# Will this change to a Trainium2 kernel pass its check?

The kernel runs 3 model parts in a row (persimmon, moonl, qwen317) on the 8 cores of one Trainium2 chip. It is written with Tile and Bass and kept as a source tree under src/, which a build step joins into one file. The check builds it, runs it in the instruction-level simulator with the race detector on, and compares the outputs with a reference. The source before the change passes.

## The change

~~~diff
--- a/src/moonl/down.py
+++ b/src/moonl/down.py
@@ -32,7 +32,7 @@
 def run(ctx, plan, squares, normed, send):
     plan.arrived = {i: ctx.tile("m_arrived", [P, c.WIDTH], BF) for i in ORDER}
     plan.y = ctx.tile("m_y1", [c.MY_TOKENS, c.WIDTH], BF)
-    pipe, ring, sums = Pipeline(ctx, "m_down"), Banks(ctx, "m_down", range(6)), Banks(ctx, "m_sum", [6, 7])
+    pipe, ring, sums = Pipeline(ctx, "m_down"), Banks(ctx, "m_down", range(6)), Banks(ctx, "m_sum", [6])
     def scatter(ex, i, part):
         ex.scatter(plan.arrived[i][:], part[:], "R (S j) f -> S (R j) f", j=OWN)
     first, *rest = ORDER
--- a/src/schedule.py
+++ b/src/schedule.py
@@ -82,11 +82,12 @@
     exchange.publish(ctx, 0, plan.y0[:], p.TILES, plan.hg_arrived)
     ctx.stage()
     ctx.const.log_and_exp(ctx)
-    sums = m_down.run(ctx, plan, lambda a: take.squares(ctx, after, plan.y, a), lambda: take.normed(ctx, after, plan.y),
-                      lambda: take.send(ctx, after))
+    def normed():
+        take.normed(ctx, after, plan.y)
+        for quarter in (2, 3):
+            q_loads.turn_keys(ctx, after, quarter, keys[quarter], Banks(ctx, "kT", [7]))
+    sums = m_down.run(ctx, plan, lambda a: take.squares(ctx, after, plan.y, a), normed, lambda: take.send(ctx, after))
     ctx.stage()
-    for quarter in (2, 3):
-        q_loads.turn_keys(ctx, after, quarter, keys[quarter], ring)
     return sums
 def qwen(ctx, before, plan, sums):
     with ctx.tc.manual_schedule(engines=ENGINES):
~~~

## Review

The diff moves the turning of key quarters 2 and 3 into normed() and shrinks the m_sum ring to bank 6, with a new kT ring on bank 7. Starting from the second hunk: what stands around these lines in src/schedule.py, and which ring did the old loop use?

~~~text
$ cat -n src/schedule.py | sed -n '50,125p'
50	        m_loads.o(ctx, plan, a - 1)
51	    if a == 1:
52	        m_loads.turn_lift(ctx, plan)
53	def moonl_begins(ctx, before, plan, a):
54	    plan.y0 = before.y
55	    if a < latent.CHUNKS:
56	        latent.squares(ctx, plan, a)
57	    if a == latent.CHUNKS - 1:
58	        latent.norm(ctx, plan)
59	def moonl(ctx, plan, after, finish_before):
60	    latent.turn_own(ctx, plan)
61	    latent.project(ctx, plan)
62	    query.run(ctx, plan)
63	    finish_before()
64	    ctx.stream.hold(plan.lat_arrived)
65	    keys = [q_loads.keys(ctx, quarter) for quarter in range(4)]
66	    m_loads.mlp(ctx, plan)
67	    q_loads.weights(ctx, after)
68	    latent.turn_all(ctx, plan)
69	    m_attention.run(ctx, plan)
70	    m_attention.lift(ctx, plan)
71	    ctx.stage()
72	    m_oproj.run(ctx, plan)
73	    ctx.stage()
74	    ring = Banks(ctx, "kT", [2, 3])
75	    for quarter in (0, 1):
76	        q_loads.turn_keys(ctx, after, quarter, keys[quarter], ring)
77	    ctx.stage()
78	    q_loads.gain(ctx, after)
79	    ctx.stream.hold(plan.hg_arrived)
80	    q_loads.values(ctx, after)
81	    m_up.run(ctx, plan)
82	    exchange.publish(ctx, 0, plan.y0[:], p.TILES, plan.hg_arrived)
83	    ctx.stage()
84	    ctx.const.log_and_exp(ctx)
85	    sums = m_down.run(ctx, plan, lambda a: take.squares(ctx, after, plan.y, a), lambda: take.normed(ctx, after, plan.y),
86	                      lambda: take.send(ctx, after))
87	    ctx.stage()
88	    for quarter in (2, 3):
89	        q_loads.turn_keys(ctx, after, quarter, keys[quarter], ring)
90	    return sums
91	def qwen(ctx, before, plan, sums):
92	    with ctx.tc.manual_schedule(engines=ENGINES):
93	        out.begin(ctx, plan, before.y)
94	        take.copies(ctx, plan)
95	        ps = q_heads.project(ctx, plan)
96	        sums[0]()
97	        q_heads.norm_and_turn(ctx, plan, ps)
98	        sums[1]()
99	        s = q_attention.scores(ctx, plan)
100	        sums[2]()
101	        q_attention.softmax(ctx, plan, s)
102	        q_attention.mix(ctx, plan)
103	        out.send(ctx, plan)
104	        warm.pe(ctx, 14, plan.w_o[:, 0, :512])
105	        out.store(ctx, plan)
106	    exchange.publish(ctx, 1, before.y[:], m.TILES, plan.arrived)
107	def run(ctx):
108	    first, second = Persimmon(), Moonl()
109	    finish, third = persimmon(ctx, first, second)
110	    sums = moonl(ctx, second, third, finish)
111	    qwen(ctx, second, third, sums)
~~~

Lines 74-76 and 88-89 show the old ring kT on banks 2 and 3 serving all four quarters, the last two after m_down.run and a ctx.stage(). Next, from the call m_down.run in the diff: where does src/moonl/down.py call normed and send, and what is allocated and pending on sums there?

~~~text
$ cat -n src/moonl/down.py | sed -n '1,75p'
1	from src.common.arena import Banks
2	from src.common.exchange import Exchange
3	from src.common.pipeline import Pipeline
4	from src.common.types import ALU, BF, ENGINES, F32, OWN, P
5	from src.moonl import config as c
6	ORDER = (4, 0, 1, 2, 3)
7	def tile(ctx, plan, i, pipe, ring):
8	    nc, part, banks = ctx.nc, ctx.tile("m_part", [P, c.WIDTH], BF), [ring.next([P, 512], F32) for _ in range(c.WIDTH // 512)]
9	    with pipe.section() as s:
10	        for a, y in enumerate(banks):
11	            cols = slice(512 * a, 512 * a + 512)
12	            for k in range(c.HT):
13	                last = nc.tensor.matmul(y[:], plan.hid[:, k, i].rearrange("p r j -> p (r j)"), plan.w_down[:, k, cols],
14	                                        start=k == 0, stop=k == c.HT - 1)
15	            engine = ("act", "dve")[(a + i) % 2]
16	            s.wait(engine, "full", s.add("full", last))
17	            s.add(engine, nc.scalar.mul(part[:, cols], y[:], 0.5) if engine == "act" else nc.vector.tensor_scalar_mul(part[:, cols], y[:], 0.5))
18	        s.finish([plan.hid, plan.w_down], "full")
19	        s.finish([part, *banks], "act", "dve")
20	    return part
21	def collect(ctx, plan, tiles, ring, chunks=range(c.WIDTH // 512), done=None):
22	    n = c.MY_TOKENS
23	    lo, hi = OWN * min(tiles), OWN * (max(tiles) + 1)
24	    for a in (512 * k for k in chunks):
25	        y = ring.next([n, 512], F32)
26	        for t, i in enumerate(tiles):
27	            ctx.nc.tensor.matmul(y[:], ctx.const.pick_i[:, i, :n], plan.arrived[i][:, a : a + 512], start=t == 0,
28	                                 stop=t == len(tiles) - 1)
29	        ctx.nc.vector.tensor_tensor(plan.y[lo:hi, a : a + 512], y[lo:hi, :], plan.x3[lo:hi, a : a + 512], ALU.add)
30	        if done:
31	            done(a // 512)
32	def run(ctx, plan, squares, normed, send):
33	    plan.arrived = {i: ctx.tile("m_arrived", [P, c.WIDTH], BF) for i in ORDER}
34	    plan.y = ctx.tile("m_y1", [c.MY_TOKENS, c.WIDTH], BF)
35	    pipe, ring, sums = Pipeline(ctx, "m_down"), Banks(ctx, "m_down", range(6)), Banks(ctx, "m_sum", [6, 7])
36	    def scatter(ex, i, part):
37	        ex.scatter(plan.arrived[i][:], part[:], "R (S j) f -> S (R j) f", j=OWN)
38	    first, *rest = ORDER
39	    with ctx.tc.manual_schedule(engines=ENGINES):
40	        with Exchange(ctx, [plan.arrived[first][:]], "m_first") as ex:
41	            scatter(ex, first, tile(ctx, plan, first, pipe, ring))
42	        parts = [tile(ctx, plan, rest[0], pipe, ring)]
43	        collect(ctx, plan, [first], sums, done=squares)
44	        normed()
45	        parts.append(tile(ctx, plan, rest[1], pipe, ring))
46	        send()
47	        with Exchange(ctx, [plan.arrived[i][:] for i in rest], "m_down") as ex:
48	            for n, i in enumerate(rest):
49	                scatter(ex, i, parts[n] if n < 2 else tile(ctx, plan, i, pipe, ring))
50	    return [lambda k=k: collect(ctx, plan, rest, sums, (k,)) for k in range(c.WIDTH // 512)]
~~~

Lines 39-50 show normed() called inside manual_schedule, between collect over m_sum and the second part; the lambdas of line 50 reuse sums inside qwen. Hazards so far: bank 7 sharing, one-bank m_sum order, key turning now in manual program order. From Banks, imported at line 1: how does a ring name, place and release its tiles?

~~~text
$ cat -n src/common/arena.py | sed -n '1,60p'
1	from contextlib import ExitStack
2	from src.common.places import PLACES, SBUF_KB
3	KB = 1024
4	BANK = 2 * KB
5	SIZE = {"bfloat16": 2, "float32": 4}
6	class Arena:
7	    def __init__(self, tc):
8	        self.stack, self.count, self.turns = ExitStack(), 0, {}
9	        self.sb = self.stack.enter_context(tc.sbuf_pool(name="arena", bufs=1))
10	        self.ps = self.stack.enter_context(tc.psum_pool(name="banks", bufs=1))
11	    def _tag(self, name):
12	        self.count += 1
13	        return f"{name}_{self.count}"
14	    def tile(self, name, shape, dtype):
15	        size, *slots = PLACES[name]
16	        turn = self.turns[name] = self.turns.get(name, -1) + 1
17	        offset, need = int(slots[turn % len(slots)] * KB), SIZE[dtype.name]
18	        for n in shape[1:]:
19	            need *= n
20	        assert need <= size * KB and offset + need <= SBUF_KB * KB and offset % 32 == 0, (name, need, size, offset)
21	        return self.sb.tile(shape, dtype, name=name, tag=self._tag(name), offset=offset)
22	    def bank(self, name, shape, dtype, bank):
23	        return self.ps.tile(shape, dtype, name=name, tag=self._tag(name), offset=bank * BANK)
24	    def close(self):
25	        self.stack.close()
26	class Banks:
27	    def __init__(self, ctx, name, banks):
28	        self.mem, self.name, self.banks, self.turn = ctx.mem, name, list(banks), 0
29	    def next(self, shape, dtype):
30	        bank = self.banks[self.turn % len(self.banks)]
31	        self.turn += 1
32	        return self.mem.bank(self.name, shape, dtype, bank)
~~~

From the diff's other names: which lines over src define and call turn_keys, kT tiles, keys, Banks and the manual or automatic schedule?

~~~text
$ grep -rnE 'turn_keys|Banks\(|manual_schedule|"kT|\.keys|\.kT|def normed|def stage|PSUM' src
src/qwen317/attention.py:7:    ps = Banks(ctx, "q_qT", [5]).next([P, c.ROWS], BF)
src/qwen317/attention.py:11:    s = Banks(ctx, "q_s", [6]).next([c.ROWS, c.PAST], F32)
src/qwen317/attention.py:14:        nc.tensor.matmul(s[32 * g : 32 * g + 32, :], qm[:, b, :], plan.kT[b // 8][:, b % 8, :], start=b < c.GROUPS,
src/qwen317/attention.py:33:    ps, pT = Banks(ctx, "q_pT", [7]).next([P, c.ST, c.ROWS], BF), ctx.tile("q_pT", [P, c.ST, c.ROWS], BF)
src/qwen317/attention.py:37:    out = Banks(ctx, "q_mix", [5]).next([P, 2, c.BATCH], F32)
src/qwen317/loads.py:22:def turn_keys(ctx, plan, quarter, k_past, ring):
src/qwen317/loads.py:24:        plan.kT = [ctx.tile("q_kT", [P, 8, c.PAST], BF) for _ in range(2)]
src/qwen317/loads.py:31:        evac.copy(ctx, plan.kT[quarter // 2][:, at : at + 2, :], ps[:])
src/qwen317/take.py:11:def normed(ctx, plan, y1):
src/qwen317/take.py:21:    spread, ps = plan.n[OWN, :].rearrange("t (p k) -> t k p", k=c.KT), Banks(ctx, "q_hT", [7]).next([P, c.KT, c.BATCH], BF)
src/qwen317/heads.py:6:    ps = Banks(ctx, "q_qkv", [4]).next([c.ROWS, 4, c.HEAD], F32)
src/qwen317/out.py:7:    plan.part_ps, plan.parts = Banks(ctx, "q_o", [3]).next([P, 512], F32), ctx.tile("q_arrived", [P, CORES, 512], BF)
src/qwen317/out.py:23:    y = Banks(ctx, "q_y2", [0]).next([P, 512], F32)
src/moonl/latent.py:22:    turn.with_gain(ctx, Banks(ctx, "m_turn", [6, 7]), plan.n1, lambda k: plan.h[:, k, :], "moonl_g_a")
src/moonl/latent.py:25:    ps = Banks(ctx, "m_kv", [0]).next([n, c.LAT + c.ROT], F32)
src/moonl/latent.py:39:    plan.latT, ring = ctx.tile("m_latT", [P, c.LT + 1, c.TOKENS], BF), Banks(ctx, "m_latT", [6, 7])
src/moonl/down.py:35:    pipe, ring, sums = Pipeline(ctx, "m_down"), Banks(ctx, "m_down", range(6)), Banks(ctx, "m_sum", [6, 7])
src/moonl/down.py:39:    with ctx.tc.manual_schedule(engines=ENGINES):
src/moonl/query.py:7:    plan.qT, ring = ctx.tile("m_qT", [P, c.HEADS, n], BF), Banks(ctx, "m_q", [4, 5])
src/moonl/query.py:16:    rot, ring = ctx.tile("m_rot", [n, c.HEADS, c.ROT], BF), Banks(ctx, "m_rot", [1, 2])
src/moonl/query.py:26:    ps = Banks(ctx, "m_rotT", [3]).next([P, c.PAIRS, n], BF)
src/moonl/query.py:32:    plan.qL, ring = ctx.tile("m_qL", [P, c.LT, c.TILES, 2, c.PAIRS, 16], BF), Banks(ctx, "m_qL", [0, 1, 2, 4, 5])
src/moonl/up.py:9:    ring = Banks(ctx, "m_gu", range(2, 2 + RING))
src/moonl/attention.py:33:    one_bank, two_banks = Banks(ctx, "m_s", [0, 1, 2, 3]), Banks(ctx, "m_s2", [0, 2])
src/moonl/attention.py:34:    ps_t, ps_m, waiting, pTs = Banks(ctx, "m_pT", [4, 5]), Banks(ctx, "m_mix", [6, 7]), [], {}
src/moonl/attention.py:43:    with ctx.tc.manual_schedule(engines={mybir.EngineType.PE}):
src/moonl/attention.py:65:    plan.mixT, ring = ctx.tile("m_mixT", [P, c.HEADS, n], BF), Banks(ctx, "m_lift", [0, 2])
src/moonl/loads.py:41:    plan.w_kT, ring = ctx.tile("m_w_kT", [P, c.HEADS, c.LAT], BF), Banks(ctx, "m_kT", [7, 6])
src/moonl/oproj.py:10:    ring = Banks(ctx, "m_x3", [4, 5, 6])
src/moonl/oproj.py:36:    turn.with_gain(ctx, Banks(ctx, "m_turn3", [0, 1]), rows, lambda k: own[:, k * n : k * n + n], "moonl_g_m", step=2)
src/schedule.py:65:    keys = [q_loads.keys(ctx, quarter) for quarter in range(4)]
src/schedule.py:74:    ring = Banks(ctx, "kT", [2, 3])
src/schedule.py:76:        q_loads.turn_keys(ctx, after, quarter, keys[quarter], ring)
src/schedule.py:89:        q_loads.turn_keys(ctx, after, quarter, keys[quarter], ring)
src/schedule.py:92:    with ctx.tc.manual_schedule(engines=ENGINES):
src/common/warm.py:5:    ps = Banks(ctx, "warm", [BANK]).next([P, 512], F32)
src/common/ctx.py:12:    def stage(self):
src/common/places.py:24:    "qT": (6, A + 24), "kT": (3, A + 30), "v": (3, A + 33), "sq": (2, A + 36), "qn": (2, A + 38, A + 40), "turned": (1, A + 42, A + 43),
src/persimmon/down.py:30:    pipe, ring, sums = Pipeline(ctx, "down"), Banks(ctx, "down", range(6)), Banks(ctx, "sum", [6])
src/persimmon/down.py:35:    with Exchange(ctx, [t[:] for t in plan.arrived], "down") as ex, ctx.tc.manual_schedule(engines=ENGINES):
(51 lines in all)
~~~

The rings hold no state but a turn; each bank tile is a fresh pool tile at a fixed offset (arena.py lines 22-32). Both quarters take bank 7, like q_hT (take.py line 21) and q_pT. From turn_keys at line 22: which engines turn and copy, and where does k_past lie?

~~~text
$ cat -n src/qwen317/loads.py | sed -n '1,60p'
1	import concourse.bass as bass
2	from src.common import evac
3	from src.common.arena import Banks
4	from src.common.stream import small
5	from src.common.types import ALU, BF, F32, OWN, P
6	from src.qwen317 import config as c
7	def weights(ctx, plan):
8	    plan.w_qkv = ctx.tile("q_w_qkv", [P, c.KT, 512], BF)
9	    plan.w_o = ctx.tile("q_w_o", [P, c.HEADS_A_KEY, c.WIDTH], BF)
10	    ctx.stream.load(plan.w_qkv, *((plan.w_qkv[:, :, lo:hi], ctx.ins[f"qwen317_w_{name}"].rearrange("(p k) c -> p k c", p=P))
11	                                  for name, lo, hi in (("q", 0, 256), ("k", 256, 384), ("v", 384, 512))))
12	    ctx.stream.rows(plan.w_o, ctx.ins["qwen317_w_o"], order="(k p) c -> p k c")
13	def cache(ctx, name):
14	    return ctx.ins[f"qwen317_{name}_past"].rearrange("b h (p s) e -> p b (h s) e", s=c.ST)
15	def values(ctx, plan):
16	    plan.v_past = ctx.tile("v_past", [P, c.BATCH, c.ST, c.HEAD], BF)
17	    ctx.stream.load(plan.v_past, *((plan.v_past[:, b : b + 8], cache(ctx, "v")[:, b : b + 8]) for b in (0, 8)))
18	def keys(ctx, quarter):
19	    k_past = ctx.tile("k_past", [P, 4, c.ST, c.HEAD], BF)
20	    ctx.stream.load(k_past, (k_past[:], cache(ctx, "k")[:, 4 * quarter : 4 * quarter + 4]))
21	    return k_past
22	def turn_keys(ctx, plan, quarter, k_past, ring):
23	    if quarter == 0:
24	        plan.kT = [ctx.tile("q_kT", [P, 8, c.PAST], BF) for _ in range(2)]
25	    for b in range(0, 4, 2):
26	        ps = ring.next([P, 2, c.PAST], BF)
27	        for a in range(2):
28	            for s in range(c.ST):
29	                ctx.nc.tensor.transpose(ps[:, a, 128 * s : 128 * s + 128], k_past[:, b + a, s, :], ctx.const.ident[:])
30	        at = 4 * (quarter % 2) + b
31	        evac.copy(ctx, plan.kT[quarter // 2][:, at : at + 2, :], ps[:])
32	def masks(ctx, plan):
33	    g = ctx.nc.gpsimd
34	    plan.of_batch, plan.source = ctx.tile("of_batch", [P, c.BATCH, c.PAIR], BF), ctx.tile("source", [P, c.PAIR], BF)
35	    plan.own_row, plan.head = ctx.tile("own_row", [P, c.PAIR], BF), ctx.tile("head", [P, 2], F32)
36	    def where(tile, pattern, base, row, op=ALU.is_equal, fill=0.0):
37	        g.affine_select(tile, tile, pattern=pattern, compare_op=op, fill=fill, base=base, channel_multiplier=row)
38	    g.memset(plan.of_batch[:], 1.0)
39	    for d in range(c.HEADS_A_KEY):
40	        where(plan.of_batch[:, :, 16 * d : 16 * d + 16], [[1, 16], [-1, 16]], 0, 0)
41	    g.memset(plan.source[:], 0.0)
42	    pid, rows = ctx.nc.sync.partition_id(), slice(OWN * c.SOURCE, OWN * c.SOURCE + OWN)
43	    small(ctx, plan.source[64:80, :OWN], ctx.const.ident[rows, bass.ds(pid * OWN, OWN)], "sync")
44	    g.memset(plan.own_row[:], 0.0)
45	    by_four = plan.own_row[:].rearrange("p (d e f) -> p d e f", d=2, f=4)
46	    for n in range(c.GROUPS):
47	        where(by_four[:, :, :, n], [[-16, 2], [-4, 4]], -33 * n, 1, ALU.not_equal, 1.0)
48	    g.memset(plan.head[:], 0.0)
49	    for n in range(c.ROWS // 16):
50	        block = ctx.tile("head_block", [P, 1], F32)
51	        g.memset(block[:], 1.0)
52	        where(block[:], [[0, 1]], -16 * n, 1, ALU.is_ge)
53	        where(block[:], [[0, 1]], 16 * n + 15, -1, ALU.is_ge)
54	        g.tensor_tensor(plan.head[:, n % 2 : n % 2 + 1], plan.head[:, n % 2 : n % 2 + 1], block[:], ALU.add)
55	def tables(ctx, plan):
56	    nc = ctx.nc
57	    plan.table = ctx.tile("q_table", [c.ROWS, 2, 2, c.HEAD], F32)
58	    raw = ctx.tile("q_raw", [c.ROWS, 4, c.HEAD], BF)
59	    for n, name in enumerate(("cos", "sin")):
60	        for half in range(2):
~~~

In src/qwen317/take.py, whose normed and send surround the moved work: what do squares, normed, send and copies put on each engine, and who uses bank 7?

~~~text
$ cat -n src/qwen317/take.py | sed -n '1,55p'
1	from src.common import exchange, norms
2	from src.common.arena import Banks
3	from src.common.types import ACT, ALU, BF, CORES, F32, P
4	from src.qwen317 import config as c
5	OWN = slice(64, 80)
6	def squares(ctx, plan, y1, a):
7	    if a == 0:
8	        plan.sums = ctx.tile("q_sums", [P, 8], F32)
9	    sq = ctx.tile("q_sq", [P, 512], BF)
10	    ctx.nc.scalar.activation(sq[OWN, :], y1[OWN, 512 * a : 512 * a + 512], ACT.Square, accum_out=plan.sums[OWN, a : a + 1])
11	def normed(ctx, plan, y1):
12	    nc, s = ctx.nc, plan.sums
13	    nc.vector.scalar_tensor_tensor(s[OWN, 3:4], s[OWN, 0:1], 2.0, s[OWN, 1:2], ALU.mult, ALU.add)
14	    nc.vector.tensor_tensor(s[OWN, 4:5], s[OWN, 3:4], s[OWN, 2:3], ALU.add)
15	    norms.inverse_root(ctx, s[OWN, 5:6], s[OWN, 4:5], c.EPS, 1.0 / c.WIDTH, OWN)
16	    n = plan.n = ctx.tile("q_n", [P, c.WIDTH], BF)
17	    nc.vector.tensor_scalar_mul(n[OWN, : c.BEFORE], y1[OWN, :], s[OWN, 5:6])
18	    nc.vector.tensor_copy(n[OWN, c.BEFORE :], n[OWN, : c.WIDTH - c.BEFORE])
19	def send(ctx, plan):
20	    nc = ctx.nc
21	    spread, ps = plan.n[OWN, :].rearrange("t (p k) -> t k p", k=c.KT), Banks(ctx, "q_hT", [7]).next([P, c.KT, c.BATCH], BF)
22	    for k in range(c.KT):
23	        nc.tensor.transpose(ps[:, k, :], spread[:, k, :], ctx.const.ident[OWN, OWN])
24	    own, plan.hT = ctx.tile("q_hT_own", [P, c.KT * c.BATCH], BF), ctx.tile("q_hT", [P, CORES, c.KT * c.BATCH], BF)
25	    nc.vector.tensor_copy(own[:], ps[:].rearrange("p k b -> p (k b)"))
26	    plan.arrived = exchange.gather(ctx, "take", plan.hT[:], own[:])
27	def copies(ctx, plan):
28	    plan.h = ctx.tile("q_h", [P, c.KT, c.ROWS], BF)
29	    got = plan.hT[:, c.SOURCE, :].rearrange("p (k b) -> p k b", b=c.BATCH)
30	    for lo, engine in ((0, ctx.nc.vector.tensor_copy), (8, ctx.nc.scalar.copy)):
31	        out = plan.h[:, lo : lo + 8, :].rearrange("p k (r b) -> p k r b", b=c.BATCH)
32	        engine(out, got[:, lo : lo + 8, :].unsqueeze(2).broadcast_to([P, 8, c.ROWS // c.BATCH, c.BATCH]))
~~~

From the q_kT tile at loads.py line 24 and PLACES at arena.py line 15: at which SBUF offsets do q_kT, the loaded keys, m_part, m_arrived, m_y1 and the tiles of take.py lie?

~~~text
$ cat -n src/common/places.py | sed -n '1,75p'
1	SBUF_KB = 207.5
2	W, A = 16.5, 145.0
3	def _const(byte, size):
4	    return (size / 1024, byte / 1024)
5	CONST = {
6	    "ident": _const(0, 256), "mask": _const(256, 256), "ones": _const(512, 256), "pick": _const(768, 32),
7	    "vec": _const(800, 480), "eps": (32 / 1024, 1280 / 1024, 1312 / 1024), "own16": _const(1344, 32), "own": _const(1376, 192),
8	    "source": _const(9248, 64), "vec_rows": _const(1632, 256), "vec_raw": _const(1888, 256), "pick_i": _const(2848, 1152),
9	    "stats": (160 / 1024, *((2144 + 160 * i) / 1024 for i in range(4))),
10	    "rows": _const(4000, 4096),
11	    "x_own": _const(8096, 4096),
12	    "q_raw": _const(8096, 1024), "own_row": _const(9120, 64), "head": _const(9184, 32), "head_block": _const(9216, 32),
13	    "table": _const(12192, 3072), "swing": _const(15264, 1536),
14	    "m_turn_k": _const(12192, 512), "m_turn_q": _const(12704, 512), "m_cs": _const(13216, 256),
15	    "q_table": _const(13472, 2048), "of_batch": _const(15520, 1024),
16	}
17	PERSIMMON = {
18	    "w_qkv_in": (24, W + 24), "w_qkv": (24, W),
19	    "w_o": (16, *(W + 24 + 16 * a for a in range(4))),
20	    "w_up": (16, *(W + 88.5 + 16 * m for m in range(2))),
21	    "w_down": (8, W, W + 8, W + 16, W + 120.5),
22	    "h": (24, A), "b_qkv": (1.5, A + 59.5), "bias": (1.5, W + 124.5), "moments": (1 / 32, A + 56.5), "first_moments": (1 / 32, A + 56.625, A + 56.6875), "all_moments": (1 / 4, A + 56.75), "x_mine": (4, A + 47), "b_col": (1, A + 57),
23	    "x": (4, *(W + 88.5 + 4 * i for i in range(6))), "n1": (4, *(W + 112.5 + 4 * i for i in range(3))),
24	    "qT": (6, A + 24), "kT": (3, A + 30), "v": (3, A + 33), "sq": (2, A + 36), "qn": (2, A + 38, A + 40), "turned": (1, A + 42, A + 43),
25	    "tmp": (2, A + 44), "p": (1.5, A + 47, A + 48.5, A + 50), "pT": (1.5, A + 51.5, A + 53, A + 54.5),
26	    "one": (1 / 32, *(A + 56 + i / 32 for i in range(16))), "mix_out": (3, A + 56.5), "mix_in": (3, A + 59.5),
27	    "cs": (0.5, A + 46), "gains": (0.5, A + 46.5),
28	    "x1": (8, A + 24), "n2": (4, A + 32), "h2": (3, A + 36), "h2_all": (9, A, A + 3, A + 9, A + 15),
29	    "hid": (12, A + 39), "relu": (1.5, A + 51, A + 52.5, A + 54), "y0": (4, A + 51),
30	    "part": (6, A + 56, A + 32), "arrived": (6, *(A + 6 * a for a in range(4))),
31	}
32	MOONL = {
33	    "m_w_q": (54, W + 24), "m_w_kv": (10.5, W + 78),
34	    "m_w_lift": (18, W + 88.5), "m_w_kT": (9, W + 106.5),
35	    "m_w_o": (12, W, W + 12, A + 39),
36	    "m_w_gu": (24, W + 24), "m_w_down": (12, W + 48),
37	    "m_n1": (3, W + 115.5), "m_h": (2, W + 118.5), "m_lat_own": (1, W + 120.5), "m_lat": (5, A), "m_latT": (5, A + 5),
38	    "m_qT": (2, A + 10), "m_rot": (1.5, A + 12), "m_t1": (3, A + 13.5), "m_t2": (3, W + 121.5), "m_rotT": (1, W + 124.5),
39	    "m_qL": (5.75, A + 32), "m_p": (1.25, A + 56, A + 57.25, A + 58.5), "m_pT": (2, A + 18, A + 20), "m_mixL": (5.75, A + 24),
40	    "m_mixT": (2, A + 30), "m_one": (1 / 32, *(A + 55 + i / 32 for i in range(16))), "m_sq": (1, A + 38),
41	    "m_x3": (6, A + 32), "m_n3": (3, A + 39), "m_h3": (2, A + 42), "m_h3_all": (7.5, W + 88.5, W + 91, W + 96),
42	    "m_hid": (5, A + 44), "m_th": (1.25, A + 10, A + 11.25), "m_gate": (1.25, A + 12.5, A + 13.75),
43	    "m_part": (3, A + 55, A + 58), "m_arrived": (3, A, A + 3, A + 6, A + 16, A + 19), "m_y1": (3, W + 116),
44	}
45	QWEN = {
46	    "k_past": (4, A + 10, W + 106.5, W + 84, W + 110.5), "v_past": (16, W),
47	    "q_kT": (8, W + 16, A + 24), "q_w_qkv": (16, W + 60), "q_w_o": (8, W + 76),
48	    "q_sums": (1 / 32, A + 61), "q_sq": (1, A + 22.5), "q_n": (4, W + 119), "q_hT_own": (0.5, W + 123), "q_hT": (4, W + 24),
49	    "q_h": (4, W + 31), "q_part": (1, W + 35), "q_arrived": (8, W + 36), "q_y2": (1, W + 44), "q_one": (0.125, W + 45),
50	    "q_qk": (1, W + 45.125), "q_u": (1, W + 46.125), "q_t": (1, W + 47.125), "q_sq2": (1, W + 48.125), "q_qkv": (0.75, W + 49.125),
51	    "q_qm": (1, W + 50), "q_p": (1, W + 51), "q_pT": (1, W + 52), "q_dot": (0.5, W + 53), "q_fresh": (0.0625, W + 53.5),
52	    "q_mix": (0.125, W + 53.625),
53	}
54	PLACES = CONST | PERSIMMON | MOONL | QWEN
~~~

places.py line 46 puts k_past quarters 2 and 3 at W+84 and W+110.5, clear of m_part, m_arrived and m_y1 (line 43) and of q_n (line 48); q_kT's second slot A+24 likewise. take.py line 21 puts q_hT on bank 7 too. The grep showed q_s on bank 6, with sums[2]() called between scores and softmax. When is s last read in src/qwen317/attention.py?

~~~text
$ cat -n src/qwen317/attention.py | sed -n '1,50p'
1	from src.common import evac
2	from src.common.arena import Banks
3	from src.common.types import ACT, ALU, AX, BF, F32, P
4	from src.qwen317 import config as c
5	def scores(ctx, plan):
6	    nc, one = ctx.nc, plan.one
7	    ps = Banks(ctx, "q_qT", [5]).next([P, c.ROWS], BF)
8	    nc.tensor.transpose(ps[:], plan.qkv[:, 0, :], ctx.const.ident[:])
9	    qm = ctx.tile("q_qm", [P, c.BATCH, c.PAIR], BF)
10	    nc.vector.tensor_tensor(qm[:], ps[:, : c.PAIR].unsqueeze(1).broadcast_to([P, c.BATCH, c.PAIR]), plan.of_batch[:], ALU.mult)
11	    s = Banks(ctx, "q_s", [6]).next([c.ROWS, c.PAST], F32)
12	    for b in range(c.BATCH):
13	        g = b % c.GROUPS
14	        nc.tensor.matmul(s[32 * g : 32 * g + 32, :], qm[:, b, :], plan.kT[b // 8][:, b % 8, :], start=b < c.GROUPS,
15	                         stop=b >= c.BATCH - c.GROUPS)
16	    dot = ctx.tile("q_dot", [c.ROWS, c.HEAD], F32)
17	    nc.vector.tensor_tensor(dot[:], plan.qkv[:, 0, :], plan.qkv[:, 1, :], ALU.mult)
18	    nc.vector.reduce_sum(one[:, 12:13], dot[:], axis=AX.X)
19	    return s
20	def softmax(ctx, plan, s):
21	    nc, one = ctx.nc, plan.one
22	    plan.p, plan.fresh = ctx.tile("q_p", [c.ROWS, c.PAST], BF), ctx.tile("q_fresh", [c.ROWS, c.PAIR], BF)
23	    nc.vector.reduce_max(one[:, 13:14], s[:], axis=AX.X)
24	    nc.vector.tensor_scalar(one[:, 14:15], one[:, 13:14], one[:, 12:13], -1.0, ALU.max, ALU.mult)
25	    nc.scalar.activation(plan.p[:], s[:], ACT.Exp, bias=one[:, 14:15], scale=1.0, accum_out=one[:, 15:16])
26	    nc.scalar.activation(one[:, 16:17], one[:, 12:13], ACT.Exp, bias=one[:, 14:15], scale=1.0)
27	    nc.vector.tensor_tensor(one[:, 17:18], one[:, 15:16], one[:, 16:17], ALU.add)
28	    nc.vector.reciprocal(one[:, 18:19], one[:, 17:18])
29	    nc.vector.tensor_scalar_mul(plan.p[:], plan.p[:], one[:, 18:19])
30	    nc.vector.tensor_scalar(plan.fresh[:], plan.own_row[:], one[:, 16:17], one[:, 18:19], ALU.mult, ALU.mult)
31	def mix(ctx, plan):
32	    nc = ctx.nc
33	    ps, pT = Banks(ctx, "q_pT", [7]).next([P, c.ST, c.ROWS], BF), ctx.tile("q_pT", [P, c.ST, c.ROWS], BF)
34	    for k in range(c.ST):
35	        nc.tensor.transpose(ps[:, k, :], plan.p[:, 128 * k : 128 * k + 128], ctx.const.ident[:])
36	    evac.copy(ctx, pT[:], ps[:])
37	    out = Banks(ctx, "q_mix", [5]).next([P, 2, c.BATCH], F32)
38	    nc.tensor.matmul(out[:].rearrange("p d b -> p (d b)"), plan.qkv[:, 2, :], plan.fresh[:], start=True, stop=False)
39	    by_head = pT[:].rearrange("p k (g d b) -> p k g d b", g=c.GROUPS, d=2)
40	    for b in range(c.BATCH):
41	        for k in range(c.ST):
42	            nc.tensor.matmul(out[:, :, b], plan.v_past[:, b, k, :], by_head[:, k, b % c.GROUPS, :, b], start=False,
43	                             stop=b == c.BATCH - 1 and k == c.ST - 1)
44	    plan.mix = ctx.tile("q_mix", [P, 3 * c.BATCH], BF)
45	    nc.gpsimd.memset(plan.mix[:, c.PAIR :], 0.0)
46	    evac.copy(ctx, plan.mix[:, : c.PAIR], out[:].rearrange("p d b -> p (d b)"))
~~~

From arena.py line 23, a pool tile with its own tag and an offset: where do the libraries decide what happens when a new tile overlaps a live one, and when a tile is released?

~~~text
$ grep -rnE 'overlap|released|def release|use.after|deadlock|Deadlock' lib/concourse
(library or docs, not printed)
~~~

attention.py lines 23 and 25 read s after sums[2]() of schedule.py line 100 would take bank 6 again. The lib grep pointed to tile_scheduler.py lines 119-146 for raised deadlocks. In docs/: is an overlapped tile released at its last use, or at the new allocation?

~~~text
$ grep -rnE 'releas|manual_schedule|bad read|same offset|overlap.*tile|tile.*overlap' docs
(library or docs, not printed)
~~~

The grep pointed to 02-tile.md: line 48 says that hand-placed tiles may overlap and a first write waits until the tiles written earlier on its bytes have had their last use; line 184, each listed engine keeps written order. How does the page end line 48, on reads of the earlier tile that come after that write?

~~~text
$ cat -n docs/trainium-docs/programming-models/02-tile.md | sed -n '44,58p'
(library or docs, not printed)
~~~

Line 246 of the same page names a release per tile depending on its accessors. From evac.copy at loads.py line 31, called in the manual region after the change: which engine does it take, and does it hold a count?

~~~text
$ cat -n src/common/evac.py | sed -n '1,40p'
1	from src.common.types import ACT, ALU
2	def copy(ctx, out, in_, scale=None, on=None):
3	    nc = ctx.nc
4	    act = ctx.turn() if on is None else on == "act"
5	    if act:
6	        if scale is None:
7	            nc.scalar.copy(out, in_)
8	        else:
9	            nc.scalar.mul(out, in_, scale)
10	    elif scale is None:
11	        nc.vector.tensor_copy(out, in_)
12	    else:
13	        nc.vector.tensor_scalar_mul(out, in_, scale)
14	def affine(ctx, out, in_, scale, bias, on=None):
15	    act = ctx.turn() if on is None else on == "act"
16	    if act:
17	        ctx.nc.scalar.activation(out, in_, ACT.Identity, bias=bias, scale=scale)
18	    else:
19	        ctx.nc.vector.tensor_scalar(out, in_, scale, bias, ALU.mult, ALU.add)
~~~

02-tile.md line 48 makes a first write wait for the last use of tiles written earlier on its bytes. evac.py line 4 picks ACT or DVE by ctx.turn() and holds no semaphore there; turn()'s own code was not read. With the wait rule and attention.py lines 11-25, does the one-bank m_sum ring complete its order in qwen?

## Verdict

1. The change puts the m_sum ring on bank 6 alone and turns key quarters 2 and 3 on bank 7 inside normed(), in the manual region of down.py line 39.
2. Before: m_part is 3 KB in bf16, 1536 columns, so there are 3 chunks. The ring's turns 0 to 2 (down.py line 43) used banks 6, 7, 6; sums[0], sums[1], sums[2] used 7, 6, 7. q_s on bank 6 (attention.py line 11) was clear of sums[2].
3. Now sums[2] takes bank 6. schedule.py lines 99-101 write scores, then sums[2](), then softmax, which reads s at attention.py lines 23 and 25.
4. By the Tile rule on offsets, the first matmul of sums[2] (down.py line 27) waits for the last use of s, the ACT Exp of line 25. That Exp needs the DVE reduce_max of line 23 through one[13:15]. The manual region keeps DVE in written order, so reduce_max stands behind the DVE add of down.py line 29, which needs that matmul. The cycle is closed: deadlock.
5. Moved keys: places.py lines 23-53 put k_past at W+84 and W+110.5 and q_kT at A+24, clear of m_part, m_arrived, m_y1, m_hid and q_n. Bank 7 tiles of kT precede q_hT and q_pT, and are read directly after their transposes, so no cycle shows there.
6. Open: the waits of the key loads' queue and the warm bank were not read; they weigh less than step 4.

Forecast: deadlock.

## The check

~~~text
tile_stack_persimmon_moonl_qwen317.py: 44 modules, 1572 lines
E   concourse.bass_interp.DeadlockException: Deadlock detected!
E   Tile m_sum_4238 (needed by I-4239, InstMatmult from src/moonl/down.py:27) is waiting for a slot of tag 'm_sum_558' of pool 'banks' (bufs=1); live tiles on the bytes of that tag's free slots: q_s_4218.
E   If tiles on the same bytes must be live at the same time, give one of them other bytes, for example with offset= or a larger ring window.
Core 0 deadlocked waiting for tile slot m_sum_4238 (space=PSUM, bytes=262144, tag=Some("m_sum_558_banks_98")) in I-4239
(cores stuck: [0]; every core's waits and its program are in check.log)
1 failed
~~~

## Finding the cause

The one-bank ring does not complete: the build stops on m_sum waiting for q_s. Two cures are open, q_s on bank 7 or m_sum back on two banks. Which bank does the warm tile of src/common/warm.py line 5 take, and which lines call warm?

~~~text
$ grep -rnE 'BANK =|warm\.|def pe|def turn\(' src
src/schedule.py:21:def persimmon(ctx, plan, after):
src/schedule.py:105:        warm.pe(ctx, 14, plan.w_o[:, 0, :512])
src/common/warm.py:3:BANK = 7
src/common/warm.py:4:def pe(ctx, count, values):
src/common/ctx.py:14:    def turn(self):
src/common/arena.py:4:BANK = 2 * KB
src/common/rotary.py:2:def turn(ctx, outs, v, table, t1, t2):
src/persimmon/ln2.py:26:    warm.pe(ctx, 8, values)
src/persimmon/ln2.py:30:    warm.pe(ctx, 7, values)
src/persimmon/attention.py:53:        warm.pe(ctx, 20, plan.xs[0][:, :512])
src/persimmon/attention.py:107:        warm.pe(ctx, 7, plan.w_o[0][:, 0, :])
~~~

In check.log, the whole output of the failed run: which waits does the build list beside the one of m_sum_4238 on q_s_4218?

~~~text
$ grep -rnE 'm_sum_4238|q_s_4218|waiting for|I-4239' check.log
2:Core 0, ins I-4240, InstMatmult from src/moonl/down.py:27 deadlocked waiting for instruction I-4239, InstMatmult from src/moonl/down.py:27 to start in instruction I-4240
3:Core 0, ins I-4241, InstMatmult from src/moonl/down.py:27 deadlocked waiting for instruction I-4240, InstMatmult from src/moonl/down.py:27 to start in instruction I-4241
4:Core 0, ins I-4242, InstMatmult from src/moonl/down.py:27 deadlocked waiting for instruction I-4241, InstMatmult from src/moonl/down.py:27 to start in instruction I-4242
5:Core 0, ins I-4243, InstTensorTensor from src/moonl/down.py:29 deadlocked waiting for instruction I-4242, InstMatmult from src/moonl/down.py:27 to complete in instruction I-4243
6:Core 0, ins I-4246, InstTensorReduce from src/qwen317/attention.py:23 deadlocked waiting for instruction I-4243, InstTensorTensor from src/moonl/down.py:29 to start in instruction I-4246
7:Core 0, ins I-4247, InstTensorScalarPtr from src/qwen317/attention.py:24 deadlocked waiting for instruction I-4246, InstTensorReduce from src/qwen317/attention.py:23 to complete in instruction I-4247
8:Core 0, ins I-4248, InstActivation from src/qwen317/attention.py:25 deadlocked waiting for instruction I-4246, InstTensorReduce from src/qwen317/attention.py:23 to complete in instruction I-4248
9:Core 0, ins I-4248, InstActivation from src/qwen317/attention.py:25 deadlocked waiting for instruction I-4247, InstTensorScalarPtr from src/qwen317/attention.py:24 to complete in instruction I-4248
10:Core 0, ins I-4249, InstActivation from src/qwen317/attention.py:26 deadlocked waiting for instruction I-4247, InstTensorScalarPtr from src/qwen317/attention.py:24 to complete in instruction I-4249
11:Core 0, ins I-4249, InstActivation from src/qwen317/attention.py:26 deadlocked waiting for instruction I-4248, InstActivation from src/qwen317/attention.py:25 to start in instruction I-4249
12:Core 0, ins I-4250, InstTensorTensor from src/qwen317/attention.py:27 deadlocked waiting for instruction I-4248, InstActivation from src/qwen317/attention.py:25 to complete in instruction I-4250
13:Core 0, ins I-4250, InstTensorTensor from src/qwen317/attention.py:27 deadlocked waiting for instruction I-4249, InstActivation from src/qwen317/attention.py:26 to complete in instruction I-4250
14:Core 0, ins I-4250, InstTensorTensor from src/qwen317/attention.py:27 deadlocked waiting for instruction I-4247, InstTensorScalarPtr from src/qwen317/attention.py:24 to start in instruction I-4250
15:Core 0, ins I-4251, InstReciprocal from src/qwen317/attention.py:28 deadlocked waiting for instruction I-4250, InstTensorTensor from src/qwen317/attention.py:27 to complete in instruction I-4251
16:Core 0, ins I-4252, InstTensorScalarPtr from src/qwen317/attention.py:29 deadlocked waiting for instruction I-4248, InstActivation from src/qwen317/attention.py:25 to complete in instruction I-4252
[cut]
~~~

warm.py line 3 sets bank 7; in qwen its one call is schedule.py line 105, after mix. check.log lines 2-9 show the cycle from I-4240 to I-4243, I-4246 and I-4248, and the output names q_s_4218 as the live tile. With q_s on bank 7, does the changed kernel pass?

The message names I-4239, the first matmul of sums[2] at down.py line 27, whose tile m_sum_4238 waits for the bytes of q_s_4218. The change set the m_sum ring of down.py line 35 from banks 6 and 7 to bank 6 alone. The ring's turn 5, sums[2], so moved from bank 7 to bank 6, where attention.py line 11 puts q_s. schedule.py writes scores, sums[2](), softmax. The matmul waits for the last use of q_s, the Exp of attention.py line 25 (I-4248). That Exp waits for the reduce_max of line 23 (I-4246), which DVE must start after the add of down.py line 29 (I-4243), which waits for the matmuls of sums[2]. The cycle is closed.

~~~diff
--- a/src/qwen317/attention.py
+++ b/src/qwen317/attention.py
@@ -8,7 +8,7 @@
     nc.tensor.transpose(ps[:], plan.qkv[:, 0, :], ctx.const.ident[:])
     qm = ctx.tile("q_qm", [P, c.BATCH, c.PAIR], BF)
     nc.vector.tensor_tensor(qm[:], ps[:, : c.PAIR].unsqueeze(1).broadcast_to([P, c.BATCH, c.PAIR]), plan.of_batch[:], ALU.mult)
-    s = Banks(ctx, "q_s", [6]).next([c.ROWS, c.PAST], F32)
+    s = Banks(ctx, "q_s", [7]).next([c.ROWS, c.PAST], F32)
     for b in range(c.BATCH):
         g = b % c.GROUPS
         nc.tensor.matmul(s[32 * g : 32 * g + 32, :], qm[:, b, :], plan.kT[b // 8][:, b % 8, :], start=b < c.GROUPS,
~~~

The check likely passes. Bank 7 holds kT and q_hT before q_s, both read before softmax, and q_pT after it, whose transposes need p and so follow the last read of q_s. The three sums in qwen then have bank 6 to themselves.

~~~text
tile_stack_persimmon_moonl_qwen317.py: 44 modules, 1572 lines
Relative error of output 0 in the simulator: 3.826e-03
Relative error of output 1 in the simulator: 5.262e-03
Relative error of output 2 in the simulator: 5.652e-03
1 passed
~~~

## Why

In src/moonl/down.py line 35 the change left the m_sum ring bank 6 alone, so the tile of sums[2], formerly on bank 7, fell on the bank of q_s (src/qwen317/attention.py line 11). In qwen, sums[2]() is written between scores and softmax. Its first matmul waited for the last use of q_s; the softmax reduce_max, which reads q_s, stood behind the add of down.py line 29, which waited for those matmuls. Tile's scheduler stopped at the build, naming m_sum_4238 and q_s_4218. With q_s moved to bank 7 and the change kept, the check passed, which bears this out. In these runs, an m_sum tile written between the scores and the softmax on q_s's own bank failed at the build, while that tile and q_s on different banks held, before the change and after the fix.

Read before the verdict: src/schedule.py:50-125, src/moonl/down.py:1-75, src/common/arena.py:1-60, src/qwen317/loads.py:1-60, src/qwen317/take.py:1-55, src/common/places.py:1-75, src/qwen317/attention.py:1-50, docs/trainium-docs/programming-models/02-tile.md:44-58, src/common/evac.py:1-40.
